# Will this change to a Trainium2 kernel pass its check?

The kernel runs 3 model parts in a row (fnetb, mingru, cerebras) on the 8 cores of one Trainium2 chip. It is written with Tile and Bass and kept as a source tree under src/, which a build step joins into one file. The check builds it, runs it in the instruction-level simulator with the race detector on, and compares the outputs with a reference. The source before the change passes.

## The change

~~~diff
--- a/src/common/exchange.py
+++ b/src/common/exchange.py
@@ -23,6 +23,7 @@
         self.mix_sent, self.x_sent = tick("mix_sent"), tick("x_sent")
         self.shares = tick("shares_in")
         self.rows, self.stats, self.slices = (tick(n) for n in ("rows_in", "stats_in", "slices_in"))
+        self.block_sent, self.rows_sent = tick("block_sent"), tick("rows_sent")
         self.hello = tick("hello")
         self.root = [[tick(f"root{i}{h}") for h in range(2 if i == 1 else 1)] for i in range(3)]
         self.reads = dict.fromkeys(range(8), 0)
@@ -66,6 +67,10 @@
         to = by(arm, rank)
         self.core.POOL.remote_dma(theirs, mine, arrived.sem, self.read.sem, **to)
         return engines(to)
+    def pass_on(self, tick):
+        self.arms(lambda arm, rank: 0, lambda rank: self.core.POOL.nop().then_inc(tick.sem, 1) if rank < 2 else None, settle=False)
+        tick.arrives(1)
+        return tick.now
     def fan_out(self, arrived, theirs, mine, await_=()):
         G, transfer = self.core.POOL, self.transfer
         def send(arm, rank):
@@ -88,7 +93,12 @@
         wait(c.POOL, c.dve, v)
         wait(c.POOL, *after)
         send = lambda arm, rank: self.transfer(arm, rank ^ 1, self.hello, t[:, 8:16], t[:, 0:8])
-        self.arms(send, lambda rank: c.POOL.wait_ge(self.hello.sem, 16))
+        def landed(rank):
+            c.POOL.wait_ge(self.hello.sem, 16)
+            if rank >= 2:
+                c.POOL.nop().then_inc(self.block_sent.sem, 1)
+                c.POOL.nop().then_inc(self.rows_sent.sem, 1)
+        self.arms(send, landed)
         c.holds(c.dve, t)
         c.holds(c.pool, t)
 
--- a/src/plan.py
+++ b/src/plan.py
@@ -27,8 +27,9 @@
     rows = [lambda: wait(core.SP, *core.table[2].now), *tables, *early_rows, *(row for pair in zip(first, small) for row in pair), *first[len(small) :]]
     rows.insert(rows.index(down[3]), lambda: core.stream.keep(DEEP))
     deep, shallow = (lambda: core.stream.keep(DEEP)), (lambda: core.stream.keep(DEPTH))
-    rows += [*gates[1:3], shallow, *gates[3:], *keys(2, 4), *y, *o, *keys(4, 7), deep, *gated[:2], *early(0, 2), *keys(7, 9), ("steps sent",), *keys(9, 10), *gated[2:], shallow]
-    rows += [*keys(10, 14), *gated_down, deep, *early(2, 8), shallow, *keys(14, 16), *later(8, 10), ("block sent",), *heads[:2], ("rows sent",)]
-    rows += [*heads[2:6], *later(10, 12), *heads[6:], *later(12, 16), *dense[:3], ("mix sent",), *dense[3:5], ("x sent",), *dense[5:]]
+    rows += [*gates[1:3], shallow, *gates[3:], *keys(2, 4), *y, *o, *keys(4, 7), deep, *early(0, 2), *keys(7, 10), *gated[:2], ("steps sent",)]
+    rows += [*gated[2:], shallow, *keys(10, 12), ("third sum sent",), *keys(12, 14), *gated_down, deep, *early(2, 8), shallow, *keys(14, 16)]
+    rows += [*heads[:3], *later(8, 9), ("block sent",), *heads[3:4], ("rows sent",), *heads[4:6], *later(9, 12), *heads[6:], *later(12, 16)]
+    rows += [*dense[:4], ("mix sent",), *dense[4:5], ("x sent",), *dense[5:]]
     core.stream.list(rows)
 
--- a/src/schedule.py
+++ b/src/schedule.py
@@ -110,13 +110,15 @@
     c.stream.pump()
     c.late = Late(c.ACT, c.rank_on_act)
     prepared = trail.prepare(c, sided)
-    c.keys.flip("aaaaaaaa")
+    c.keys.flip("aaaaaa")
     received = carry.receive(c)
-    c.keys.flip("aaaaa")
+    c.keys.flip("aaaaaaa")
     counts = trail.trail(c, carry.combine(c, received), prepared)
     c.stream.pump()
     product = lambda s: out.product(c, s, "go", 6, lambda f: (c.dve, counts[s, f]), "out_bias")
     sums.send(c, 2, product(1))
+    c.marks["third sum sent"] = c.sum_sent
+    c.stream.pump()
     preload(c, F.Sqrt)
     product(0)
 def gated_part(c):
@@ -130,7 +132,7 @@
     preload(c, F.Sqrt)
     c.stream.pump()
     sums.send(c, 3, blocks.product(c, 0, counts), s=0)
-    c.marks["block sent"] = c.sum_sent
+    c.marks["block sent"] = c.links.pass_on(c.links.block_sent)
     c.stream.pump()
     c.keys.flip("adadadadadadad")
     return counts
@@ -142,7 +144,8 @@
     wait(c.POOL, *c.links.cast.now)
     wait(c.POOL, c.act, a)
     wait(c.POOL, c.dve, d)
-    c.marks["rows sent"] = c.pool, c.links.fan_out(c.links.rows, c.mem["row_in"][:], lambda h: rows[64 * h : 64 * h + 64])
+    c.links.fan_out(c.links.rows, c.mem["row_in"][:], lambda h: rows[64 * h : 64 * h + 64])
+    c.marks["rows sent"] = c.links.pass_on(c.links.rows_sent)
     c.stream.pump()
     counted = norm.stats(c, [rows[:, 0:384], rows[:, 384:768]], cerebras.EPS, True, [(c.act, a), (c.dve, d)], quick=True)
     wait(c.POOL, *counted[1])
~~~

## Review

Where across src/ are marks, pump, flip, sum_sent and the greeting through hello used?

~~~text
$ grep -rnE 'marks|sum_sent|\.pump\(|\.flip\(|hello|mix_sent|x_sent|greet|fan_out|settle=' src
src/schedule.py:44:    c.stream.pump()
src/schedule.py:51:    c.links.greet(c.table[5].now)
src/schedule.py:65:    c.stream.pump()
src/schedule.py:69:    c.stream.pump()
src/schedule.py:90:    c.stream.pump()
src/schedule.py:91:    c.keys.flip("a")
src/schedule.py:93:    c.keys.flip("aaaaaa")
src/schedule.py:95:    c.keys.flip("a")
src/schedule.py:98:    c.keys.flip("dddd")
src/schedule.py:110:    c.stream.pump()
src/schedule.py:113:    c.keys.flip("aaaaaaaa")
src/schedule.py:115:    c.keys.flip("aaaaa")
src/schedule.py:117:    c.stream.pump()
src/schedule.py:124:    c.keys.flip("adada")
src/schedule.py:126:    c.stream.pump()
src/schedule.py:131:    c.stream.pump()
src/schedule.py:133:    c.marks["block sent"] = c.sum_sent
src/schedule.py:134:    c.stream.pump()
src/schedule.py:135:    c.keys.flip("adadadadadadad")
src/schedule.py:145:    c.marks["rows sent"] = c.pool, c.links.fan_out(c.links.rows, c.mem["row_in"][:], lambda h: rows[64 * h : 64 * h + 64])
src/schedule.py:146:    c.stream.pump()
src/schedule.py:150:    v = c.links.fan_out(c.links.stats, c.mem["stat_in"][:, 0:4], lambda h: stat[64 * h : 64 * h + 64], both)
src/schedule.py:160:    c.stream.pump()
src/schedule.py:161:    c.keys.flip("adad")
src/schedule.py:163:    c.stream.pump()
src/schedule.py:166:    ready = intake.flip(c, normalized)
src/schedule.py:175:    c.stream.pump()
src/schedule.py:182:    c.stream.pump()
src/schedule.py:185:    c.stream.pump()
src/schedule.py:189:    c.stream.pump()
src/schedule.py:191:    ready = widen.flip(c, widen.normalize(c))
src/common/sums.py:28:    c.sum_sent = c.pool, c.links.to_pair(c.links.pair[e], c.links.sent, into[:], out[:])
src/common/core.py:23:        self.marks = {}
src/common/stream.py:53:            if row[0] in c.marks:
src/common/stream.py:54:                wait(c.SP, *c.marks[row[0]])
src/common/stream.py:55:            return row[0] in c.marks
src/common/consts.py:6:    "ident32": ("const", 0, (128, 128), F32), "ident": ("const", 512, (128, 128), BF), "ones": ("const", 1984, (1, 128), BF), "hello": ("const", 2240, (16, 16), BF),
src/common/exchange.py:23:        self.mix_sent, self.x_sent = tick("mix_sent"), tick("x_sent")
src/common/exchange.py:26:        self.hello = tick("hello")
src/common/exchange.py:37:    def gather(self, arrived, theirs, mine, settle=True, pattern="R p f -> S p R f", read=None):
(54 lines in all)
~~~

The lines showed that marks reach stream.py 53-55. In src/common/stream.py, what does a mark row wait on, on which engine, and what do keep and pump do when a mark is not yet set?

~~~text
$ cat -n src/common/stream.py | sed -n '1,80p'
1	from src.common.arena import REGION
2	from src.common.tick import Tick, wait, waits
3	UNIT, UNITS, DEPTH, DEEP = 1536, REGION["ring"][1] // 1536, 6, 9
4	RUN = 1536
5	PART = 2048
6	def cut(out, source):
7	    shape = out.shape
8	    n, d = (1, shape[1]) if len(shape) == 2 else shape[1:]
9	    run = RUN if 2 * d > RUN else None
10	    if len(shape) == 2:
11	        k = -(-2 * d // PART)
12	        return [(out[:, i * d // k : (i + 1) * d // k], source[:, i * d // k : (i + 1) * d // k], run) for i in range(k)]
13	    if run:
14	        return [(out[:, i, :], source[:, i, :], run) for i in range(n)]
15	    step = -(-n // -(-2 * n * d // PART))
16	    return [(out[:, i : min(i + step, n), :], source[:, i : min(i + step, n), :], None) for i in range(0, n, step)]
17	class Load:
18	    def __init__(self, name, source, shape, units, at):
19	        self.name, self.source, self.shape, self.units, self.at = name, source, shape, units, at
20	        self.tensor, self.landed, self.freed = None, [], None
21	class Stream:
22	    def __init__(self, core):
23	        self.core, self.ticks = core, [Tick(core.tc, f"load{i}") for i in range(DEEP)]
24	        self.rows, self.loads, self.by_name, self.next, self.head, self.issued = [], [], {}, 0, 0, 0
25	        self.flown, self.depth = [], DEPTH
26	        self.placed = {}
27	    def list(self, rows):
28	        for row in rows:
29	            if callable(row) or len(row) != 4:
30	                self.rows.append(row)
31	                continue
32	            name, source, shape, units = row
33	            if self.head % UNITS + units > UNITS:
34	                self.head += UNITS - self.head % UNITS
35	            load = Load(name, source, shape, units, self.head)
36	            self.head += units
37	            self.rows.append(load)
38	            self.loads.append(load)
39	            self.by_name[name] = load
40	    def keep(self, depth):
41	        self.depth = depth
42	    def pump(self):
43	        while self.next < len(self.rows) and self.write(self.rows[self.next]):
44	            self.next += 1
45	    def write(self, row):
46	        c = self.core
47	        if isinstance(row, Load):
48	            return self.ring_load(row)
49	        if callable(row):
50	            row()
51	            return True
52	        if len(row) == 1:
53	            if row[0] in c.marks:
54	                wait(c.SP, *c.marks[row[0]])
55	            return row[0] in c.marks
56	        if row[4] not in c.free:
57	            return False
58	        self.placed[row[0]] = self.fly(row[3], row[1], row[2], c.free[row[4]])
59	        return True
60	    def fly(self, out, source, tensor, free):
61	        c, raised = self.core, []
62	        for to, piece, run in cut(out, source):
63	            tick = self.ticks[len(self.flown) % DEEP]
64	            if len(self.flown) >= self.depth:
65	                wait(c.SP, *self.flown[-self.depth])
66	            waits(c.SP, free)
67	            self.flown.append((tick, tick.by(c.SP.dma_start(out=to, in_=piece, max_dma_last_dim=run), 16)))
68	            raised.append(self.flown[-1])
69	            c.holds(tick, tensor)
70	        return raised
71	    def ring_load(self, load):
72	        c, i = self.core, self.issued
73	        over = [x for x in self.loads[:i] if x.at < load.at + load.units - UNITS and x.at + x.units > load.at - UNITS]
74	        if any(x.freed is None for x in over):
75	            return False
76	        load.tensor = c.mem.place(load.name, "ring", load.at % UNITS * UNIT, load.shape)
77	        load.landed = self.fly(load.tensor[:], load.source, load.tensor, [(c.pe, max(x.freed for x in over))] if over else [])
78	        self.issued += 1
79	        return True
80	    def use(self, *names):
~~~

A mark row emits its wait on SP in list order (lines 52-55); a ring load needs each overlapped earlier load to be freed (71-75); keep changes the depth at line 64, so a switch from nine to six waits on a different earlier load. In src/plan.py, which rows and order does the list hold before and around lines 27-33?

~~~text
$ cat -n src/plan.py | sed -n '1,40p'
1	from src.cerebras import config as cerebras_config
2	from src.cerebras import plan as cerebras
3	from src.common import columns, consts, shared
4	from src.common.stream import DEEP, DEPTH
5	from src.common.tick import wait
6	from src.fnetb import config as fnetb_config
7	from src.fnetb import plan as fnetb
8	from src.mingru import config as mingru_config
9	from src.mingru import plan as mingru
10	def place(core):
11	    for table in (consts.PLAN, columns.PLAN, shared.PLAN, fnetb.TENSORS, mingru.TENSORS, cerebras.TENSORS):
12	        core.mem.plan(table)
13	    core.columns.list(core.early, fnetb_config.COLUMNS)
14	    core.columns.list(core.small, mingru_config.COLUMNS + cerebras_config.COLUMNS)
15	def stream(core):
16	    ins, values = core.ins, core.mem["values"]
17	    keys = lambda first, last: cerebras.keys(ins, first, last)
18	    early = lambda a, b: cerebras.values(ins, values, a, b, "values, first half")
19	    later = lambda a, b: cerebras.values(ins, values, a, b, "values, second half")
20	    first = (("gain_row", "fnetb_g_b0"), ("bias_row", "fnetb_b_b0"), ("down_bias", "fnetb_b_m0down"))
21	    last = (("out_bias", "mingru_b_o"), ("v_bias", "cerebras_b_v"), ("o_bias", "cerebras_b_o"), ("end_bias", "cerebras_b_down"))
22	    early_rows = core.columns.loads(0) + [lambda v=v: consts.put(core, core.early, *v) for v in first]
23	    small = core.columns.loads(1) + [lambda v=v: consts.put(core, core.last, *v) for v in last]
24	    tables, up, down, gates, sides = fnetb.tables(ins), fnetb.up(ins), fnetb.down(ins), mingru.gates(ins), mingru.sides(ins)
25	    gated, gated_down, heads, dense = mingru.up(ins), mingru.down(ins), cerebras.heads(ins), cerebras.dense(ins)
26	    first, y, o = [*up, *down, *keys(0, 2), *gates[:1]], sides[:3], sides[3:]
27	    rows = [lambda: wait(core.SP, *core.table[2].now), *tables, *early_rows, *(row for pair in zip(first, small) for row in pair), *first[len(small) :]]
28	    rows.insert(rows.index(down[3]), lambda: core.stream.keep(DEEP))
29	    deep, shallow = (lambda: core.stream.keep(DEEP)), (lambda: core.stream.keep(DEPTH))
30	    rows += [*gates[1:3], shallow, *gates[3:], *keys(2, 4), *y, *o, *keys(4, 7), deep, *gated[:2], *early(0, 2), *keys(7, 9), ("steps sent",), *keys(9, 10), *gated[2:], shallow]
31	    rows += [*keys(10, 14), *gated_down, deep, *early(2, 8), shallow, *keys(14, 16), *later(8, 10), ("block sent",), *heads[:2], ("rows sent",)]
32	    rows += [*heads[2:6], *later(10, 12), *heads[6:], *later(12, 16), *dense[:3], ("mix sent",), *dense[3:5], ("x sent",), *dense[5:]]
33	    core.stream.list(rows)
~~~

The old list at plan.py 27-32 puts gated[:2] ahead of keys(7, 10) and the mark "block sent" ahead of all heads; the change moves gated[:2] behind those keys and the first three heads ahead of the mark. schedule.py sets marks at 133 and 145 and flips 12 banks, then 13, 5, 14 and 4 by lines 91-161, and the change moves two flips past carry.receive. Which lines of src/ define the keys flip, the steps mark, and the stream uses and frees?

~~~text
$ grep -rnE 'def flip|stream\.use|stream\.free|BANKS|marks\[|c\.free\[|core\.free|self\.free|class Keys' src
src/schedule.py:4:from src.cerebras.keys import BANKS, Keys
src/schedule.py:133:    c.marks["block sent"] = c.sum_sent
src/schedule.py:145:    c.marks["rows sent"] = c.pool, c.links.fan_out(c.links.rows, c.mem["row_in"][:], lambda h: rows[64 * h : 64 * h + 64])
src/schedule.py:162:    assert c.keys.n == BANKS
src/common/flip.py:11:def flip(core, xt, ready, rows, by, gain, bias=None):
src/common/core.py:22:        self.free = {}
src/common/stream.py:20:        self.tensor, self.landed, self.freed = None, [], None
src/common/stream.py:54:                wait(c.SP, *c.marks[row[0]])
src/common/stream.py:58:        self.placed[row[0]] = self.fly(row[3], row[1], row[2], c.free[row[4]])
src/fnetb/down.py:4:    w = c.stream.use(*(f"fdown{k}" for k in range(6)))
src/fnetb/down.py:21:        c.stream.free(*(f"fdown{k}" for k in range(6)))
src/fnetb/tokens.py:30:    c.free["values, first half"] = [c.pe.now]
src/fnetb/columns.py:7:        rhs = lambda h, name=name: c.stream.use(name)[:, 384 * h : 384 * h + 384]
src/fnetb/columns.py:14:        c.stream.free(*names)
src/fnetb/up.py:9:    w = c.stream.use(*(f"fup{k}" for k in range(6)))
src/fnetb/up.py:27:    c.stream.free(*(f"fup{k}" for k in range(6)))
src/mingru/gates.py:18:    c.stream.use(*(f"g{n}{k}" for n in "fu" for k in range(3)))
src/mingru/gates.py:39:        c.stream.free(*(f"g{n}{k}" for n in "fu" for k in range(3)))
src/mingru/trail.py:21:    c.free["values, second half"] = [c.dve.now]
src/mingru/sides.py:13:    core.stream.use(*(f"gy{k}" for k in range(3)))
src/mingru/sides.py:18:    c.stream.free(*(f"gy{k}" for k in range(3)))
src/mingru/up.py:8:    loads = c.stream.use(*(f"{n}{k}" for n in ("mg", "mu") for k in range(2)))
src/mingru/up.py:25:    c.stream.free(*(f"{n}{k}" for n in ("mg", "mu") for k in range(2)))
src/mingru/blocks.py:13:    w, terms = c.stream.use(*(f"md{k}" for k in range(4))), []
src/mingru/blocks.py:21:        c.stream.free(*(f"md{k}" for k in range(4)))
src/mingru/out.py:4:    w = c.stream.use(*(f"{name}{k}" for k in range(chunks // 2)))
src/mingru/out.py:15:        c.stream.free(*(f"{name}{k}" for k in range(chunks // 2)))
src/mingru/carry.py:27:    c.marks["steps sent"] = c.pool.now
src/cerebras/mix.py:32:    c.marks["mix sent"] = c.links.mix_sent.now
src/cerebras/intake.py:15:def flip(core, counts):
src/cerebras/widen.py:20:def flip(core, ready):
src/cerebras/dense.py:21:    c.stream.use(*(f"cd{f}" for f in chunks))
src/cerebras/dense.py:30:    c.stream.use(*(f"cu{k}" for k in range(6)))
src/cerebras/dense.py:36:    c.stream.free(*(f"{n}{k}" for n in ("cu", "cd") for k in range(6)))
src/cerebras/scores.py:3:from src.cerebras.keys import BANKS
src/cerebras/scores.py:7:    assert keys.n == BANKS
src/cerebras/heads.py:28:    w = c.stream.use(*(f"c{n}{k}" for k in range(3)))
src/cerebras/heads.py:37:    c.stream.free(*(f"c{n}{k}" for k in range(3)))
src/cerebras/heads.py:42:    w = c.stream.use(*(f"cv{k}" for k in range(3)))
src/cerebras/heads.py:48:    c.stream.free(*(f"cv{k}" for k in range(3)))
(48 lines in all)
~~~

The grep printed the uses in fnetb, mingru, cerebras/dense.py and cerebras/heads.py, the steps mark at carry.py 27 and the frees of values at tokens.py 30 and trail.py 21; it did not show the flip of keys. In src/cerebras/keys.py, how does flip take a ring load and free it, and on which engines does it wait?

~~~text
$ cat -n src/cerebras/keys.py | sed -n '1,60p'
1	from src.common import ring
2	from src.common.tick import wait
3	BANKS = 48
4	class Keys:
5	    def __init__(self, core):
6	        self.core, self.n = core, 0
7	    def flip(self, engines):
8	        c = self.core
9	        out = c.mem["flipped_keys"][:]
10	        for letter in engines:
11	            i, part = divmod(self.n, 3)
12	            w, at = c.stream.use(f"key{i}"), 4 + self.n % 4
13	            bank = ring.take(c, at)
14	            for s in range(4):
15	                to = bank[:].rearrange("p (f s n) -> p s f n", f=4, s=4)[:, s]
16	                ins = c.PE.matmul(to, lhsT=w[:, part, 128 * s : 128 * s + 128], rhs=c.mem["ident"][:].rearrange("p (f n) -> p f n", f=4), start=True, stop=True)
17	            v = c.pe.by(ins)
18	            c.holds(c.pe, bank, c.mem["ident"], c.stream.by_name[f"key{i}"].tensor)
19	            if part == 2:
20	                c.stream.free(f"key{i}")
21	            eng, tick = (c.ACT, c.act) if letter == "a" else (c.DVE, c.dve)
22	            wait(eng, c.pe, v)
23	            piece = out[:, 4 * self.n : 4 * self.n + 4, :].rearrange("p f s -> p (f s)")
24	            tick.by(eng.copy(piece, bank[:]) if letter == "a" else eng.tensor_copy(piece, bank[:]))
25	            ring.done(c, at, tick)
26	            c.holds(tick, c.mem["flipped_keys"])
27	            self.n += 1
~~~

flip in keys.py takes three banks per key load and frees the load with its third bank (lines 11-20), and it pumps nothing itself. Which units do keys, heads and dense have in src/cerebras/plan.py?

~~~text
$ cat -n src/cerebras/plan.py | sed -n '1,75p'
1	from src.common.arena import BF, F32
2	TENSORS = {
3	    "v_bias": ("const", 5440, (1, 384), BF), "o_bias": ("const", 6208, (1, 192), BF), "ones32": ("const", 6592, (128, 1), F32),
4	    "quarter": ("const", 6624, (128, 192), BF),
5	    "flipped_keys": ("keys", 0, (128, 192, 128), BF), "values": ("values", 0, (128, 48, 512), BF),
6	    "row_in": ("act", 16896, (64, 768), BF), "rows_in": ("act", 23040, (64, 768), BF), "stat_in": ("act", 39584, (64, 8), F32),
7	    "all_mix": ("act", 26112, (128, 8, 192), BF),
8	    "all_x": ("act", 18432, (128, 8, 102), F32), "x_sent": ("act", 29600, (128, 102), F32), "h_t": ("act", 3072, (128, 12, 64), BF), "q_t": ("act", 4608, (128, 192), BF),
9	    "k_t": ("act", 4992, (128, 192), BF), "qk": ("act", 5376, (128, 192), F32), "new_v": ("act", 36608, (64, 384), BF),
10	    "spread": ("act", 37376, (64, 3, 64), BF), "scores": ("act", 0, (128, 192), F32), "weights": ("act", 768, (64, 384), BF),
11	    "fourfold": ("act", 23040, (64, 3, 4, 128), BF), "weights_t": ("act", 34656, (128, 4, 192), BF), "mix_t": ("act", 36192, (128, 192), BF),
12	    "x_own": ("act", 37760, (128, 192), F32), "end_bias": ("act", 30368, (1, 192), BF),
13	    "x_slice": ("act", 30752, (128, 192), BF), "peak": ("act", 31136, (64, 16), F32), "y_own": ("act", 31200, (128, 192), BF),
14	    "wide_rows": ("act", 31584, (128, 1536), BF), "h2_t": ("act", 0, (128, 12, 128), BF), "hidden3": ("act", 3072, (128, 6, 128), BF),
15	    "shares": ("act", 6144, (128, 1536), BF), "came": ("act", 26112, (128, 8, 192), BF),
16	}
17	def by_fours(source):
18	    return source.rearrange("b h s e -> (b h s e)").rearrange("(q p x) -> p q x", p=128, x=512)
19	def keys(ins, first, last):
20	    source = by_fours(ins["cerebras_k_past"])
21	    return [(f"key{i}", source[:, 3 * i : 3 * i + 3, :], (128, 3, 512), 2) for i in range(first, last)]
22	def values(ins, tensor, first, last, key):
23	    source = by_fours(ins["cerebras_v_past"])
24	    return [(f"value{i}", source[:, 3 * i : 3 * i + 3, :], tensor, tensor[:, 3 * i : 3 * i + 3, :], key) for i in range(first, last)]
25	def heads(ins):
26	    fours = lambda name: ins[name].rearrange("(k c p) d -> k p c d", p=128, c=4)
27	    return [(f"c{n}{k}", fours(f"cerebras_w_{n}")[k], (128, 4, 384), 2) for n in "qkv" for k in range(3)]
28	def dense(ins):
29	    up = ins["cerebras_w_up"].rearrange("(k c p) d -> k p c d", p=128, c=2)
30	    down = ins["cerebras_w_down"]
31	    rows = [("co", ins["cerebras_w_o"].rearrange("(c p) d -> p c d", p=128), (128, 12, 192), 3)]
32	    return rows + [(f"cu{k}", up[k], (128, 2, 768), 2) for k in range(6)] + [(f"cd{k}", down[128 * k : 128 * k + 128, :], (128, 1536), 2) for k in range(6)]
~~~

The units of the gated, down, gate and side loads decide the ring together with those of keys and heads. Which units do they have in src/mingru/plan.py, and in which order are they listed?

~~~text
$ cat -n src/mingru/plan.py | sed -n '1,75p'
1	from src.common.arena import BF, F32
2	LATER = 24576
3	TENSORS = {
4	    "state": ("values", LATER, (128, 6, 256), BF), "product": ("values", LATER + 6144, (128, 6, 256), BF),
5	    "decay": ("values", LATER + 12288, (128, 4, 128), F32), "drop": ("values", LATER + 14336, (128, 4, 128), F32),
6	    "feed": ("values", LATER + 16384, (128, 4, 128), F32), "side": ("values", LATER + 18432, (128, 6, 256), BF),
7	    "last": ("values", LATER + 22528, (128, 2, 12), F32),
8	    "step": ("values", LATER + 22624, (128, 12), F32), "carries": ("values", LATER + 23072, (128, 48), F32),
9	    "carry": ("values", LATER + 23328, (128, 2, 6), F32), "joined": ("values", LATER + 23392, (128, 2, 48), F32),
10	    "step_t": ("act", 35680, (12, 128), F32), "steps_t": ("act", 31584, (96, 2, 128), F32), "picked": ("act", 32608, (96, 128), F32), "opened": ("act", 3072, (128, 2, 256), BF),
11	    "forget_bias": ("const", 5376, (128, 12), F32), "out_bias": ("const", 3840, (1, 768), BF),
12	}
13	def pairs(ins, name):
14	    return ins[name].rearrange("(k c p) d -> k p c d", p=128, c=2)
15	def gates(ins):
16	    w = {n: pairs(ins, f"mingru_w_{n}") for n in "fu"}
17	    return [(f"g{n}{k}", w[n][k], (128, 2, 768), 2) for k in range(3) for n in "fu"]
18	def sides(ins):
19	    return [(f"g{n}{k}", pairs(ins, f"mingru_w_{n}")[k], (128, 2, 768), 2) for n in "yo" for k in range(3)]
20	def up(ins):
21	    w = {n: ins[f"mingru_w_m{m}"].rearrange("(k c p) d -> k p c d", p=128, c=3) for n, m in (("mg", "gate"), ("mu", "up"))}
22	    return [(f"{n}{k}", w[n][k], (128, 3, 1024), 4) for k in range(2) for n in ("mg", "mu")]
23	def down(ins):
24	    return [(f"md{k}", pairs(ins, "mingru_w_mdown")[k], (128, 2, 768), 2) for k in range(4)]
~~~

The ring begins with the fnetb loads. Which units do tables, up and down have in src/fnetb/plan.py?

~~~text
$ cat -n src/fnetb/plan.py | sed -n '1,60p'
1	from src.common.arena import BF, F32
2	LATER = 24576
3	TENSORS = {
4	    "cos_t": ("values", 0, (128, 2, 1024), BF), "sin_t": ("values", 4096, (128, 2, 1024), BF), "x_cols": ("values", 8192, (128, 8, 384), BF),
5	    "angles": ("values", 14336, (128, 8, 512), BF), "x_rows": ("values", LATER, (128, 768), BF), "mixed": ("values", LATER + 3072, (128, 3, 512), BF),
6	    "gain_rows": ("values", LATER + 6144, (128, 768), BF), "bias_rows": ("values", LATER + 7680, (128, 768), BF),
7	    "wide": ("values", LATER + 9216, (128, 768), F32), "gain_row": ("act", 23040, (1, 768), BF), "bias_row": ("act", 24576, (1, 768), BF),
8	    "down_bias": ("const", 2304, (1, 768), BF),
9	}
10	def tables(ins):
11	    w = {t: ins[f"fnetb_{t}_d"] for t in ("cos", "sin")}
12	    return [(f"{t}_d{j}", w[t][128 * j : 128 * j + 128, :], (128, 768), 1) for j in range(3) for t in w]
13	def up(ins):
14	    w = ins["fnetb_w_m0up"]
15	    return [(f"fup{k}", w[128 * k : 128 * k + 128, :], (128, 1536), 2) for k in range(6)]
16	def down(ins):
17	    w = ins["fnetb_w_m0down"].rearrange("(k c p) d -> k p c d", p=128, c=2)
18	    return [(f"fdown{k}", w[k], (128, 2, 768), 2) for k in range(6)]
~~~

stream.py line 3 takes the number of ring units from REGION in src/common/arena.py. What size has the ring, and how are tensors placed there?

~~~text
$ cat -n src/common/arena.py | sed -n '1,75p'
1	from concourse import mybir
2	BF, F32 = mybir.dt.bfloat16, mybir.dt.float32
3	REGION = {"const": (0, 7168), "keys": (7168, 49152), "values": (56320, 49152), "ring": (105472, 67584), "act": (173056, 39744)}
4	END = 212800
5	class Arena:
6	    def __init__(self, nc):
7	        self.nc, self.base = nc, -(-nc.sbuf_base // 32) * 32
8	        nc.alloc_sbuf_tensor("arena", [128, END], mybir.dt.uint8)
9	        self.banks = [nc.alloc_psum_tensor(f"bank{i}", [128, 512], F32) for i in range(8)]
10	        self.at = {}
11	    def place(self, name, region, offset, shape, dtype=BF):
12	        start, size = REGION[region]
13	        n = 2 if dtype == BF else 4
14	        for d in shape[1:]:
15	            n *= d
16	        assert offset + n <= size, (name, offset + n, size)
17	        assert offset % 32 == 0, name
18	        t = self.nc.alloc_sbuf_tensor_at(name, list(shape), dtype, offset=self.base + start + offset)
19	        self.at[name] = t
20	        return t
21	    def plan(self, table):
22	        for name, row in table.items():
23	            self.place(name, *row)
24	    def __getitem__(self, name):
25	        return self.at[name]
~~~

arena.py gives the ring 67584 bytes and mingru/plan.py places state, product, step, carries, carry and joined from 24576 on in the values region, where the later value loads land; on ranks 2 to 7 value10 to value15 no longer wait for the block and row sends. Which engines and sends in src/mingru/carry.py still read or write those tensors?

~~~text
$ cat -n src/mingru/carry.py | sed -n '1,70p'
1	from concourse import bass, mybir
2	from src.common.tick import wait
3	A = mybir.AluOpType
4	def in_order(core, tile, width):
5	    flat, places = tile[:].rearrange("p s c -> p (s c)"), core.places
6	    return flat[:, bass.ds(places.first[width], width)], flat[:, bass.ds(places.second[width], width)]
7	def join(core, v):
8	    c, V, step = core, core.DVE, core.mem["step"]
9	    first, second = in_order(c, c.mem["last"], 12)
10	    two = lambda ap: ap.rearrange("p (k f) -> p k f", k=2)
11	    wait(V, c.dve, v)
12	    v = c.dve.by(V.tensor_tensor(two(step[:]), two(first), second[:, 6:12].unsqueeze(1).broadcast_to([128, 2, 6]), op=A.mult))
13	    wait(V, c.dve, v)
14	    v = c.dve.by(V.tensor_tensor(step[:, 0:6], step[:, 0:6], second[:, 0:6], op=A.add))
15	    c.holds(c.dve, step, c.mem["last"])
16	    return v
17	def exchange(core, v):
18	    c, mem, bank = core, core.mem, core.bank[0]
19	    wait(c.PE, c.dve, v)
20	    w = c.pe.by(c.PE.transpose(bank[0:12, 0:128], mem["step"][:], mem["ident32"][:]))
21	    wait(c.DVE, c.pe, w)
22	    v = c.dve.by(c.DVE.tensor_copy(mem["step_t"][:], bank[0:12, 0:128]))
23	    c.DVE.memset(mem["joined"][:], 0.0)
24	    c.cleared = c.dve.by(c.DVE.memset(mem["steps_t"][:, 0, :], 0.0))
25	    wait(c.POOL, c.dve, v)
26	    c.links.gather(c.links.ends, mem["steps_t"][:, 1, :], mem["step_t"][:], False, "R p f -> S (R p) f")
27	    c.marks["steps sent"] = c.pool.now
28	    c.holds(c.pe, *c.names("step", "ident32"), bank)
29	    c.holds(c.dve, mem["step_t"])
30	    c.holds(c.pool, mem["step_t"])
31	def receive(core):
32	    c, mem, bank = core, core.mem, core.bank[0]
33	    wait(c.ACT, c.dve, c.cleared)
34	    c.ACT.wait_ge(c.links.ends.sem, c.late.count)
35	    steps = mem["steps_t"][:].rearrange("p s f -> p (s f)")[:, bass.ds(c.late.column, 128)]
36	    wait(c.PE, c.act, c.act.by(c.ACT.copy(mem["picked"][:], steps)))
37	    v = c.pe.by(c.PE.transpose(bank[:, 0:96], mem["picked"][:], mem["ident32"][0:96, 0:96]))
38	    c.holds(c.pe, mem["picked"], mem["ident32"], bank)
39	    c.holds(c.act, mem["steps_t"], mem["picked"])
40	    c.holds(c.dve, mem["steps_t"])
41	    return v
42	def combine(core, received):
43	    c, V, out, joined = core, core.DVE, core.mem["carries"], core.mem["joined"]
44	    steps = c.bank[0][:, 0:72].rearrange("p (g h k) -> p h k g", g=3, h=2)
45	    wait(V, c.pe, received)
46	    for k in (0, 1):
47	        to = joined[:, k, :].rearrange("p (h f g) -> p h f g", h=2, g=4)[:, :, :, 1:4]
48	        v = c.dve.by(V.tensor_copy(to, steps[:, :, 6 * k : 6 * k + 6]))
49	    wait(V, c.dve, v)
50	    v = c.dve.by(V.tensor_tensor_scan(out[:], joined[:, 1, :], joined[:, 0, :], 0.0, op0=A.mult, op1=A.add))
51	    wait(V, c.dve, v)
52	    entering = out[:, bass.ds(c.places.entering, 6, step=4)]
53	    first, second = in_order(c, c.mem["carry"], 6)
54	    ends, _ = in_order(c, c.mem["last"], 12)
55	    V.tensor_copy(first, entering)
56	    v = c.dve.by(V.tensor_tensor(second, entering, ends[:, 6:12], op=A.mult))
57	    wait(V, c.dve, v)
58	    v = c.dve.by(V.tensor_tensor(second, second, ends[:, 0:6], op=A.add))
59	    c.holds(c.dve, out, joined, *c.names("carry", "last"), c.bank[0])
60	    return v
~~~

carry.py showed the gather at 26 moving step_t and steps_t, which mingru/plan.py line 10 places in act and not in values, and step, joined, carries and carry being used by DVE and PE (12-20, 43-58). Does the DVE tick at src/mingru/trail.py 21 come after the last access of PE, ACT or Pool to the second-half tensors?

~~~text
$ cat -n src/mingru/trail.py | sed -n '1,45p'
1	from concourse import mybir
2	from src.common.tick import wait
3	A = mybir.AluOpType
4	def prepare(core, sided):
5	    c, mem, V = core, core.mem, core.DVE
6	    wait(V, c.act, sided)
7	    for name in ("product", "state"):
8	        v = c.dve.by(V.tensor_tensor(mem[name][:], mem[name][:], mem["side"][:], op=A.mult))
9	    c.holds(c.dve, *c.names("product", "state", "side"))
10	    return v
11	def trail(core, carried, prepared):
12	    c, mem, V = core, core.mem, core.DVE
13	    wait(V, c.dve, max(carried, prepared))
14	    counts = {}
15	    for s in (1, 0):
16	        at = slice(128 * s, 128 * s + 128)
17	        for f in range(6):
18	            ins = V.scalar_tensor_tensor(mem["hidden"][:, f, at], mem["product"][:, f, at], mem["carry"][:, s, f : f + 1], mem["state"][:, f, at], op0=A.mult, op1=A.add)
19	            counts[s, f] = c.dve.by(ins)
20	    c.holds(c.dve, *c.names("product", "state", "carry", "hidden"))
21	    c.free["values, second half"] = [c.dve.now]
22	    return counts
~~~

trail.py 6-21 showed DVE waiting for the last ACT tick of sides before it multiplies and taking its tick after the last read. Still open are the bytes of side, under value14: does src/mingru/sides.py write it on ACT alone, with the returned tick last?

~~~text
$ cat -n src/mingru/sides.py | sed -n '1,40p'
1	from concourse import mybir
2	from src.common import ring
3	from src.common.project import project, tokens
4	from src.common.tick import wait
5	from src.mingru.gates import weight
6	SILU = mybir.ActivationFunctionType.Silu
7	def fill(core, xt, i, pieces):
8	    bank = ring.take(core, i)
9	    for n, (f, slot) in enumerate(pieces):
10	        ins = project(core, bank[:, 128 * n : 128 * n + 128], weight(core, "gy", f), xt, slot)
11	    return core.pe.by(ins)
12	def begin(core, xt):
13	    core.stream.use(*(f"gy{k}" for k in range(3)))
14	    return fill(core, xt, 7, [(f, 0) for f in range(4)])
15	def end(core, xt, begun):
16	    c, side = core, core.mem["side"]
17	    counts = [begun, fill(c, xt, 4, [(4, 0), (4, 1), (5, 0), (5, 1)]), fill(c, xt, 5, [(f, 1) for f in range(4)])]
18	    c.stream.free(*(f"gy{k}" for k in range(3)))
19	    outs = (side[:, 0:4, tokens(0)], side[:, 4:6, :], side[:, 0:4, tokens(1)])
20	    for i, v, out in zip((7, 4, 5), counts, outs):
21	        wait(c.ACT, c.pe, v)
22	        c.act.by(c.ACT.activation(out, c.bank[i][:].rearrange("p (a t) -> p a t", a=out.shape[1]), SILU))
23	        ring.done(c, i, c.act)
24	    c.holds(c.pe, xt, *c.bank[4:8])
25	    c.holds(c.act, side)
26	    return c.act.n
~~~

sides.py 20-26 writes side on ACT and returns the ACT count after the last write, which trail.py 6 makes DVE wait for, so the DVE tick at trail.py 21 follows it. How the simulator orders loads after a switch from depth nine to six was not fully read. Does the changed kernel pass?

## Verdict

1. The change reorders ring loads, moves two flips after carry.receive, and replaces two Pool marks with semaphores that ranks 2 to 7 raise in greet, so there SP no longer waits for the block and row sends.
2. Values: value10 to value15 lose that order on those ranks. stream.py 66 still makes each wait on the DVE tick of trail.py 21. DVE has by then waited for PE at carry.py 21 and for ACT at trail.py 6. The gather moves act tensors (mingru/plan.py 10).
3. Ring: stream.py 73-77 waits for PE frees. The ring has 44 units (67584/1536). cq0 to cq2 at 112 to 118 overlie key7 to key9 at 68 to 74, freed by banks 23, 26 and 29, all flipped before the pump at schedule.py 126. mg0 overlies key0 and key1, flipped before line 110.
4. Counts: each core raises each new semaphore once, in greet or in pass_on, and pass_on returns count 1.
5. Blocking: the marks "block sent" and "rows sent" each wait for a Pool nop emitted earlier, and the loads PE needs before it stand ahead.
6. Heaviest risk, still open: load semaphores after a switch from depth nine to six, where SP waits for n-6 and not n-9. The old list has the same switch after values, so likely harmless.

Forecast: passes.

## The check

~~~text
tile_stack_fnetb_mingru_cerebras.py: 52 modules, 1817 lines
Relative error of output 0 in the simulator: 3.646e-03
Relative error of output 1 in the simulator: 6.632e-03
Relative error of output 2 in the simulator: 7.648e-03
1 passed
~~~

## What the pass rests on

The changed kernel passed, with errors below 0.008 and no race reported. On ranks 2 to 7 SP passes "block sent" at once, so ck0 over mg0 is held back by the PE count of stream.py 77. Where in src/mingru/up.py does PE read mg0, and after which wait?

~~~text
$ cat -n src/mingru/up.py | sed -n '1,30p'
1	from concourse import bass, mybir
2	from src.common import ring
3	from src.common.project import project
4	from src.common.tick import wait, waits
5	A, SILU = mybir.AluOpType, mybir.ActivationFunctionType.Silu
6	def up(core, xt, ready):
7	    c, mem, counts, last = core, core.mem, {}, [0, 0]
8	    loads = c.stream.use(*(f"{n}{k}" for n in ("mg", "mu") for k in range(2)))
9	    w = {"mg": loads[:2], "mu": loads[2:]}
10	    two = lambda ap: ap.rearrange("p (a t) -> p a t", a=2)
11	    for slot in (0, 1):
12	        waits(c.PE, ready[slot])
13	        for p in range(4):
14	            bank, r = ring.take(c, 4 + p), p % 2
15	            for j, name in enumerate(("mg", "mg", "mu", "mu")):
16	                at = 128 * (2 * p + j % 2)
17	                ins = project(c, bank[:, 128 * j : 128 * j + 128], lambda k: w[name][k // 3][:, k % 3, at : at + 128], xt, slot)
18	            wait(c.ACT, c.pe, c.pe.by(ins))
19	            wait(c.ACT, c.dve, last[r])
20	            a = c.act.by(c.ACT.activation(mem["opened"][:, r, :], bank[:, 0:256], SILU))
21	            wait(c.DVE, c.act, a)
22	            ins = c.DVE.tensor_tensor(mem["hidden"][:, 2 * p : 2 * p + 2, bass.ds(c.slots[0][slot], 128)], two(bank[:, 256:512]), two(mem["opened"][:, r, :]), op=A.mult)
23	            last[r] = counts[p, slot] = c.dve.by(ins)
24	            ring.done(c, 4 + p, c.dve)
25	    c.stream.free(*(f"{n}{k}" for n in ("mg", "mu") for k in range(2)))
26	    c.holds(c.pe, xt, *c.bank[4:8])
27	    c.holds(c.act, mem["opened"], *c.bank[4:8])
28	    c.holds(c.dve, mem["opened"], mem["hidden"])
29	    return counts
~~~

up.py showed PE reading mg0 in matmuls after waiting for ready[slot] (line 12), with the free at line 25. No lines showed an order between those matmuls and ck0 on ranks 2 to 7 other than stream.py 77. What does the check report when that one PE wait is withheld from ck0?

The PE wait of stream.py 77 holds ck0 (ring units 118 to 120, over the first half of mg0) until gated.up has read mg0. Before the change every rank also waited for "block sent" ahead of ck0, after those matmuls. Now ranks 2 to 7 pass that mark on the count raised in greet. Without the wait, SP there should start ck0 once cq0 to cq2 and value8 are issued, while PE still has to read mg0 at mingru/up.py 17, so those matmuls should meet the bytes of ck0.

~~~diff
--- a/src/common/stream.py
+++ b/src/common/stream.py
@@ -74,7 +74,7 @@
         if any(x.freed is None for x in over):
             return False
         load.tensor = c.mem.place(load.name, "ring", load.at % UNITS * UNIT, load.shape)
-        load.landed = self.fly(load.tensor[:], load.source, load.tensor, [(c.pe, max(x.freed for x in over))] if over else [])
+        load.landed = self.fly(load.tensor[:], load.source, load.tensor, [(c.pe, max(x.freed for x in over))] if over and load.name != "ck0" else [])
         self.issued += 1
         return True
     def use(self, *names):
~~~

The check likely fails on workers 3 to 8 with a bad read of mg0, a PE matmul finding bytes last written through ck0, or else with a RaceCondition between that DMA write and the matmul.

~~~text
tile_stack_fnetb_mingru_cerebras.py: 52 modules, 1817 lines
E   concourse.bass_interp.WorkerRaceCondition: Worker process crashed during simulation: 3 (exit code 1), 4 (exit code 1), 5 (exit code 1), 6 (exit code 1), 7 (exit code 1), 8 (exit code 1)
E   Worker 3 raised bass_rust.RaceCondition: Single-core race (core 2)
E   READ(timed_kernel/mg0_3618) without proper synchronization with prior op WRITE(timed_kernel/ck0_5249) that updates load4 to 240, but this READ only waited on load4 >= 160. The prior op is SDMA packets on HWDGE queue of SP (qSPDynamicHW) engines 0,1,2,3,4,5,6,7,8,9,10,11,12,13,14,15 (#156 on engine 0).
E   Prior Instruction I-5251 :  SP DMACopy wait:S[load7]>=224 out=[dt.bfloat16@timed_kernel/ck0_5249_set:[[1536, 128], [384, 2], [1, 384]]] in=[dt.bfloat16@cerebras_w_k_set:[[384, 128], [49152, 2], [1, 384]]] queue=qSPDynamicHW mode=Copy oob_is_err=True cce_op=AluOpType.bypass single_packet=False ant_dge_precooked=True  update:S[load4]+=16 layer=timed_kernel
E   Current Instruction I-4552 :  PE Matmult wait:S[act]>=77 out=[dt.float32@bank4_set:[[512, 128], [1, 128]]] in=[dt.bfloat16@timed_kernel/xt0_102_set:[[1536, 128], [1, 128]], dt.bfloat16@timed_kernel/mg0_3618_set:[[3072, 128], [1, 128]]] start_tensor_calc=True stop_tensor_calc=False tile_size=(128, 128) tile_position=(0, 0)  layer=timed_kernel
E   Prior WRITE AP: PhysicalAccessPattern(ap=[[1536, 128], [384, 2], [1, 384]], offset=0, dtype=dt.bfloat16, dynamic_ap_info=None, memref='timed_kernel/ck0_5249', memsetref='timed_kernel/ck0_5249_set', shape_register=None, bass_ap=None)
E   Current READ AP: PhysicalAccessPattern(ap=[[3072, 128], [1, 128]], offset=0, dtype=dt.bfloat16, dynamic_ap_info=None, memref='timed_kernel/mg0_3618', memsetref='timed_kernel/mg0_3618_set', shape_register=None, bass_ap=None)
E   Shadow view of prior WRITE:917
E   Shadow view of current READ:489
E   Prior Instruction Traceback:
E     File "test_sim_stack_fnetb_mingru_cerebras.py", line 1161, in test_tile_stack_fnetb_mingru_cerebras
E       _rtest()
E     File "test_sim_stack_fnetb_mingru_cerebras.py", line 867, in test_tile_stack_fnetb_mingru_cerebras
E       _ret = tile_stack_fnetb_mingru_cerebras_kernel(tc, ins, outs)
E     File "src/main.py:17, in tile_stack_fnetb_mingru_cerebras_kernel
E       schedule__run(tc, ins, outs)
E     File "src/schedule.py:25, in schedule__run
E       schedule__attention(c, schedule__hand_over(c, schedule__gated_part(c)))
E     File "src/schedule.py:136, in schedule__gated_part
E       c.stream.pump()
E     File "src/common/stream.py:43, in pump
E       while self.next < len(self.rows) and self.write(self.rows[self.next]):
E     File "src/common/stream.py:48, in write
E       return self.ring_load(row)
E     File "src/common/stream.py:77, in ring_load
E       load.landed = self.fly(load.tensor[:], load.source, load.tensor, [(c.pe, max(x.freed for x in over))] if over and load.name != "ck0" else [])
E     File "src/common/stream.py:67, in fly
E       self.flown.append((tick, tick.by(c.SP.dma_start(out=to, in_=piece, max_dma_last_dim=run), 16)))
E   Current Instruction Traceback:
E     File "test_sim_stack_fnetb_mingru_cerebras.py", line 1161, in test_tile_stack_fnetb_mingru_cerebras
E       _rtest()
E     File "test_sim_stack_fnetb_mingru_cerebras.py", line 867, in test_tile_stack_fnetb_mingru_cerebras
E       _ret = tile_stack_fnetb_mingru_cerebras_kernel(tc, ins, outs)
E     File "src/main.py:17, in tile_stack_fnetb_mingru_cerebras_kernel
E       schedule__run(tc, ins, outs)
E     File "src/schedule.py:25, in schedule__run
E       schedule__attention(c, schedule__hand_over(c, schedule__gated_part(c)))
E     File "src/schedule.py:131, in schedule__gated_part
E       counts = mingru_up__up(c, mem["xt0"], ready)
E     File "src/mingru/up.py:17, in mingru_up__up
...
E     File "src/common/project.py:6, in common_project__project
E       ins = core.PE.matmul(out, lhsT=w(k), rhs=x[:, slot, k, :], start=k == 0, stop=k == n - 1, skip_group_check=True)
E   caused by RuntimeError: in instruction I-4552: OpDebugInfo(OpDebugInfoData { op_name: None, tensorizer_id: None, filename: Some("tile_stack_fnetb_mingru_cerebras.py"), lineno: Some(1302), bass_funcname: Some("common_project__project"), kernel_name: Some("test_tile_stack_fnetb_mingru_cerebras:timed_kernel"), 
E   (The other workers' errors are in this exception's `raised`, and on stderr.)
1 failed
~~~

## Why

In the changed kernel ranks 2 to 7 raise block_sent in greet (src/common/exchange.py), so on them the mark "block sent" no longer holds SP behind the block send. ck0 lies over the first half of mg0, and the PE count that src/common/stream.py line 77 attaches to its load keeps it behind the matmuls of src/mingru/up.py line 17. That kernel passed; with the wait withheld from ck0 alone, workers 3 to 8 crashed, and worker 3 reported a RaceCondition between the ck0 write on SP's queue and a PE read of mg0. The runs do not isolate the DVE wait of the value loads, the semaphore counts or the switch from depth nine to six. In these runs ring loads held with their waits on PE's count, and ck0 raced on worker 3 once its wait was withheld.

Read before the verdict: src/common/stream.py:1-80, src/plan.py:1-40, src/cerebras/keys.py:1-60, src/cerebras/plan.py:1-75, src/mingru/plan.py:1-75, src/fnetb/plan.py:1-60, src/common/arena.py:1-75, src/mingru/carry.py:1-70, src/mingru/trail.py:1-45, src/mingru/sides.py:1-40.
